# Will this change to a Trainium2 kernel pass its check?

The kernel runs 3 model parts in a row (whispd, granmoe, helium) on the 8 cores of one Trainium2 chip. It is written with Tile and Bass and kept as a source tree under src/, which a build step joins into one file. The check builds it, runs it in the instruction-level simulator with the race detector on, and compares the outputs with a reference. The source before the change passes.

## The change

~~~diff
--- a/src/common/stream.py
+++ b/src/common/stream.py
@@ -1,7 +1,7 @@
 RING = 8
 class Load:
-    def __init__(self, name, dst, src, after=(), ahead=RING):
-        self.name, self.dst, self.src, self.after, self.ahead = name, dst, src, after, ahead
+    def __init__(self, name, dst, src, after=()):
+        self.name, self.dst, self.src, self.after, self.ahead, self.gap = name, dst, src, after, RING, 0
 def slot(k, i):
     return k.sem(f"stream.{i % RING}")
 def complete(k, engine, i):
@@ -14,6 +14,8 @@
             if before >= 0:
                 complete(k, k.sp, before)
         k.sp.dma_start(out=load.dst, in_=load.src).then_inc(slot(k, i), 16)
+        for _ in range(load.gap):
+            k.sp.nop()
 def need(k, engine, index, name):
     complete(k, engine, index[name])
 
--- a/src/granmoe/experts.py
+++ b/src/granmoe/experts.py
@@ -55,11 +55,11 @@
     hidden(k, 0)
     for e in range(1, EXPERTS):
         products(k, e, ORDERS[e][:4], index)
-        if e < 3:
-            fold.matrix(k, e + 1, 0, index)
-        turned(k, e - 1)
-        if e < 3:
-            fold.matrix(k, e + 1, 1, index)
+        for m in (0, 1):
+            if m == 1:
+                turned(k, e - 1)
+            if e == 1:
+                fold.matrix(k, 3, m, index)
         products(k, e, ORDERS[e][4:], index)
         hidden(k, e)
         down(k, e - 1, index)
--- a/src/pace.py
+++ b/src/pace.py
@@ -1,17 +1,11 @@
 STEPS = (
-    ("wco.0", 5, ()),
-    ("wco.3", 3, ()),
-    ("wup.0", 8, (("kv.vals", 6),)),
-    ("wu0.4", 3, ()),
-    ("wd0.2", 8, (("cross.mix_t", 1),)),
-    ("wu1.0", 3, ()),
-    ("wd1.0", 8, (("mlp.part", 2),)),
-    ("wd1.2", 8, (("hand.act", 1), ("hand.dve", 1))),
+    ("wco.0", 5, 3),
+    ("wg0.0", 5, 8),
+    ("k_cache.0", 8, 0),
 )
 def set(loads):
-    steps, ahead = {name: (n, after) for name, n, after in STEPS}, loads[0].ahead
+    steps, (ahead, gap) = {name: (n, gap) for name, n, gap in STEPS}, (loads[0].ahead, 0)
     for load in loads:
-        ahead, after = steps.pop(load.name, (ahead, ()))
-        load.ahead, load.after = ahead, (*after, *load.after)
+        load.ahead, load.gap = ahead, gap = steps.pop(load.name, (ahead, gap))
     assert not steps, steps
 
--- a/src/schedule.py
+++ b/src/schedule.py
@@ -119,6 +119,7 @@
     handover.scatter(k)
     fold.expert(k, 1, index)
     handover.emit(k)
+    fold.expert(k, 2, index)
 def granmoe(k, index):
     cache.zeros(k)
     exchange.blank_elsewhere(k, k.t.y0_rest, k.t.y1, k.t.y2)
~~~

## Review

The diff removes every after-wait that src/pace.py set on the loads. This look opens src/common/stream.py: how are load.after and load.ahead turned into waits before a dma_start?

~~~text
$ cat -n src/common/stream.py | sed -n '1,60p'
1	RING = 8
2	class Load:
3	    def __init__(self, name, dst, src, after=(), ahead=RING):
4	        self.name, self.dst, self.src, self.after, self.ahead = name, dst, src, after, ahead
5	def slot(k, i):
6	    return k.sem(f"stream.{i % RING}")
7	def complete(k, engine, i):
8	    engine.wait_ge(slot(k, i), 16 * (i // RING + 1))
9	def issue(k, loads, first=0, end=None):
10	    for i, load in list(enumerate(loads))[first:end]:
11	        for name, count in load.after:
12	            k.sp.wait_ge(k.sem(name), count)
13	        for before in sorted({i - load.ahead, i - RING}):
14	            if before >= 0:
15	                complete(k, k.sp, before)
16	        k.sp.dma_start(out=load.dst, in_=load.src).then_inc(slot(k, i), 16)
17	def need(k, engine, index, name):
18	    complete(k, engine, index[name])
~~~

The diff drops the after lists of src/pace.py and the ahead parameter of Load. This look greps the whole of src/: who builds Load objects, with which after or ahead arguments, and where are the pace and the stream invoked?

~~~text
$ grep -rnE 'Load\(|after|ahead|pace|stream\.|fold\.' src
src/pace.py:12:    steps, ahead = {name: (n, after) for name, n, after in STEPS}, loads[0].ahead
src/pace.py:14:        ahead, after = steps.pop(load.name, (ahead, ()))
src/pace.py:15:        load.ahead, load.after = ahead, (*after, *load.after)
src/schedule.py:1:from src import pace
src/schedule.py:15:    pace.set(every)
src/schedule.py:23:    stream.issue(k, every, 0, 1)
src/schedule.py:25:    stream.issue(k, every, 1)
src/schedule.py:107:    fold.expert(k, 0, index)
src/schedule.py:120:    fold.expert(k, 1, index)
src/common/arena.py:2:from types import SimpleNamespace
src/common/arena.py:21:    t = SimpleNamespace()
src/common/stream.py:3:    def __init__(self, name, dst, src, after=(), ahead=RING):
src/common/stream.py:4:        self.name, self.dst, self.src, self.after, self.ahead = name, dst, src, after, ahead
src/common/stream.py:6:    return k.sem(f"stream.{i % RING}")
src/common/stream.py:11:        for name, count in load.after:
src/common/stream.py:13:        for before in sorted({i - load.ahead, i - RING}):
src/common/context.py:1:from types import SimpleNamespace
src/common/context.py:17:        self.at = SimpleNamespace(
src/whispd/out_proj.py:18:def gather(k, name, src, out, after):
src/whispd/out_proj.py:19:    wait(k, k.pool, after)
src/whispd/loads.py:24:    return [Load(f"{dst}.{i}", w[:, n * i : n * i + n, :], src[:, n * i : n * i + n, :]) for i in range(pieces)]
src/whispd/loads.py:27:    mem = [Load(f"mem.{a}", k.t.mem[:, a:b, :], mem[:, a:b, :]) for a, b in ((0, 1), (1, 3), (3, 6))]
src/whispd/loads.py:29:    down = [Load(f"wdown.{m}", k.t.wdown[:, m, :], down[:, m, :]) for m in range(6)]
src/whispd/loads.py:31:        Load("x", k.t.x[0:96], k.ins["whispd_x"].rearrange("(p r) d -> r p d", p=2)),
src/granmoe/experts.py:59:            fold.matrix(k, e + 1, 0, index)
src/granmoe/experts.py:62:            fold.matrix(k, e + 1, 1, index)
src/granmoe/loads.py:16:                out += [Load(f"{short}{e}.{s + c}", dst[:, s + c : s + c + 2, :], rows[:, c : c + 2, :]) for c in range(0, n, 2)]
src/granmoe/loads.py:18:        out += [Load(f"wd{e}.{c}", dst[:, c, :], rows[:, c, :]) for c in range(4)]
src/helium/loads.py:15:        out += [Load(f"{name}_cache.{n}", dst[:, 8 * n : 8 * n + 8, :], src[:, 8 * n : 8 * n + 8, :], READ_OUT) for n in range(3)]
src/helium/loads.py:25:            out.append(Load(f"w{name}_h.{i}", dst[:, h, c : c + n, :], src[:, h, c : c + n, :], READ_OUT))
src/helium/loads.py:26:    after, src = (*READ_OUT2, ("x2", 16)), k.ins["helium_w_o"].rearrange("(j p) n -> p j n", p=128)
src/helium/loads.py:27:    out += [Load(f"woh.{i}", t.woh[:, 4 * i : 4 * i + 4, :], src[:, 4 * i : 4 * i + 4, :], after) for i in range(4)]
~~~

The grep answers that src/helium/loads.py passes after lists, which the new pace leaves in place, and that whispd and granmoe loads carry none. This look follows the Load and pace.set lines into src/schedule.py: what is the load order?

~~~text
$ cat -n src/schedule.py | sed -n '1,80p'
1	from src import pace
2	from src.common import consts, exchange, stream, tables, vectors, warm
3	from src.common.order import wait
4	from src.granmoe import combine, experts, fold
5	from src.granmoe import loads as granmoe_loads
6	from src.granmoe import tokens as granmoe_tokens
7	from src.helium import attend, cache, output
8	from src.helium import loads as helium_loads
9	from src.helium import qkv as helium_qkv
10	from src.helium import tokens as helium_tokens
11	from src.whispd import biases, cross_attn, cross_kv, cross_q, handover, loads, mlp, norms, out_proj, qkv, self_attn
12	NORM = 28
13	def emit(k):
14	    every = loads.weights(k) + granmoe_loads.weights(k) + helium_loads.caches(k) + helium_loads.weights(k)
15	    pace.set(every)
16	    index = {load.name: i for i, load in enumerate(every)}
17	    enter(k, every)
18	    whispd(k, index)
19	    granmoe(k, index)
20	    helium(k, index)
21	    settle(k)
22	def enter(k, every):
23	    stream.issue(k, every, 0, 1)
24	    vectors.fetch(k, k.sp, "gain", loads.group(k, "gain"))
25	    stream.issue(k, every, 1)
26	    tables.logs(k)
27	    k.locate()
28	    vectors.fetch(k, k.pool, "keys", loads.group(k, "keys"))
29	    consts.emit(k)
30	    consts.below_keys(k, 0, 3)
31	    vectors.fetch(k, k.pool, "values", loads.group(k, "values"))
32	    vectors.fetch(k, k.pool, "out", loads.below_x(k))
33	    exchange.meet(k)
34	    for name in ("cross", "mlp"):
35	        vectors.fetch(k, k.pool, name, loads.group(k, name))
36	    vectors.fetch(k, k.pool, "granmoe", granmoe_loads.vectors(k))
37	    vectors.fetch(k, k.pool, "helium", helium_loads.vectors(k))
38	def whispd(k, index):
39	    self_attention(k, index)
40	    cross_attention(k, index)
41	    feed_forward(k, index)
42	def self_attention(k, index):
43	    t = k.t
44	    wait(k, k.pe, ("consts.pool", 1), ("consts.dve", 2))
45	    warm.spin(k, 30, bank=3)
46	    norms.statistics(k, index)
47	    norms.normalize(k)
48	    cross_kv.turned(k, 0, index)
49	    cross_kv.lifted(k, 0)
50	    norms.first_gains(k)
51	    qkv.seed(k)
52	    biases.keys(k)
53	    norms.turn_in(k)
54	    cross_kv.product_keys(k, 0, index)
55	    cross_kv.keys_copied(k, 0)
56	    consts.below_keys(k, 3, 8)
57	    cross_kv.product_values(k, 0, index)
58	    cross_kv.values_copied(k, 0)
59	    qkv.queries(k, index)
60	    qkv.keys(k, index)
61	    cross_kv.turned(k, 1, index)
62	    cross_kv.lifted(k, 1)
63	    self_attn.scores(k)
64	    self_attn.maxima(k)
65	    consts.below_keys(k, 8, 12)
66	    qkv.values(k, index)
67	    self_attn.rows(k)
68	    biases.values(k)
69	    self_attn.shift(k)
70	    self_attn.mix(k)
71	    cross_kv.product_keys(k, 1, index)
72	    self_attn.turned(k)
73	    cross_kv.keys_copied(k, 1)
74	    out_proj.gather(k, "heads", t.mix_t, t.mix_all, ("self.dve", 7))
75	    source_tiles(k, index)
76	    out_proj.project(k, "heads", index, "wo", t.mix_all)
77	def source_tiles(k, index):
78	    for i in range(1, 6):
79	        if i < 5:
80	            cross_kv.turned(k, i + 1, index)
~~~

The same grep showed the fold.expert lines at src/schedule.py 107 and 120. This look opens their surroundings: what stands between the two folds and the run of the experts?

~~~text
$ cat -n src/schedule.py | sed -n '81,150p'
81	            cross_kv.lifted(k, i + 1)
82	        if i > 1:
83	            cross_kv.product_keys(k, i, index)
84	            cross_kv.keys_copied(k, i)
85	        cross_kv.product_values(k, i, index)
86	        cross_kv.values_copied(k, i)
87	        if i == 2:
88	            out_proj.seed_x(k, index)
89	        if i == 3:
90	            cross_kv.piece(k, 0)
91	            cross_q.seed(k)
92	            norms.other_gains(k)
93	    cross_kv.piece(k, 1)
94	def cross_attention(k, index):
95	    t = k.t
96	    wait(k, k.pe, ("kv.keys", 12))
97	    warm.spin(k, 24, bank=6)
98	    norms.before_cross(k)
99	    cross_q.emit(k, index)
100	    warm.spin(k, 8, bank=6)
101	    cross_attn.emit(k, lambda: out_proj.seed_bias(k))
102	    cross_attn.finish(k)
103	    out_proj.gather(k, "heads2", t.mix_t2, t.mix_all2, ("cross.mix_t", 1))
104	    mlp.seed(k)
105	    warm.spin(k, 36, bank=3)
106	    granmoe_tokens.gain(k)
107	    fold.expert(k, 0, index)
108	    consts.emit_folds(k)
109	    cache.rotation(k)
110	    out_proj.project(k, "heads2", index, "wco", t.mix_all2)
111	def feed_forward(k, index):
112	    warm.spin(k, NORM, bank=3)
113	    norms.before_mlp(k)
114	    tables.gelu(k)
115	    mlp.up(k, index)
116	    mlp.quarter(k)
117	    tables.logs(k)
118	    mlp.down(k, index)
119	    handover.scatter(k)
120	    fold.expert(k, 1, index)
121	    handover.emit(k)
122	def granmoe(k, index):
123	    cache.zeros(k)
124	    exchange.blank_elsewhere(k, k.t.y0_rest, k.t.y1, k.t.y2)
125	    granmoe_tokens.turned(k)
126	    granmoe_tokens.factor(k)
127	    tables.silu(k)
128	    granmoe_tokens.eighth(k)
129	    experts.emit(k, index)
130	    combine.part(k)
131	def helium(k, index):
132	    tables.logs(k)
133	    combine.scatter_helium(k)
134	    cache.keys(k, 0, index)
135	    cache.keys(k, 1, index)
136	    combine.gather_helium(k)
137	    cache.keys(k, 2, index)
138	    warm.spin(k, 16, bank=4)
139	    helium_tokens.emit(k)
140	    combine.scattered(k)
141	    helium_qkv.project(k, index)
142	    helium_qkv.rotate(k)
143	    attend.scores(k)
144	    attend.soft(k)
145	    attend.turned(k)
146	    attend.mix(k, index)
147	    combine.output(k)
148	    output.residual(k)
149	    warm.spin(k, 12, bank=7)
150	    output.emit(k, index)
~~~

The grep showed Load lines with READ_OUT and READ_OUT2 in src/helium/loads.py, which the new pace keeps. This look reads them: which waits guard the k_cache and later loads, and which destinations do they write?

~~~text
$ cat -n src/helium/loads.py | sed -n '1,40p'
1	from src.common.stream import Load
2	READ_OUT = (("kv.pv", 6),)
3	READ_OUT2 = (("cq.pe", 1), ("heads2.pe", 2))
4	def vectors(k):
5	    t = k.t
6	    rows = [(t.hel_gain_in[:].rearrange("p (h c) -> p h c", h=2), k.ins["helium_g_a"].rearrange("(h p c) -> p h c", h=2, c=8))]
7	    for out, name in ((t.cos_in, "cos"), (t.sin_in, "sin")):
8	        src = k.ins["helium_" + name].rearrange("o i -> i o")
9	        rows += [(out[odd:128:2, :], src) for odd in (0, 1)]
10	    return rows
11	def caches(k):
12	    out = []
13	    for name in ("k", "v"):
14	        src, dst = k.ins[f"helium_{name}_past"].rearrange("b o s e -> s (b o) e"), getattr(k.t, name + "_cache")
15	        out += [Load(f"{name}_cache.{n}", dst[:, 8 * n : 8 * n + 8, :], src[:, 8 * n : 8 * n + 8, :], READ_OUT) for n in range(3)]
16	    return out
17	def weights(k):
18	    t, out = k.t, []
19	    for name, pieces in (("q", 4), ("k", 2), ("v", 2)):
20	        src = k.ins["helium_w_" + name].rearrange("(h p c) n -> p h c n", h=2, c=8)
21	        dst = getattr(t, f"w{name}_h")[:].rearrange("p (h c) n -> p h c n", h=2)
22	        n = 16 // pieces
23	        for i in range(pieces):
24	            h, c = divmod(n * i, 8)
25	            out.append(Load(f"w{name}_h.{i}", dst[:, h, c : c + n, :], src[:, h, c : c + n, :], READ_OUT))
26	    after, src = (*READ_OUT2, ("x2", 16)), k.ins["helium_w_o"].rearrange("(j p) n -> p j n", p=128)
27	    out += [Load(f"woh.{i}", t.woh[:, 4 * i : 4 * i + 4, :], src[:, 4 * i : 4 * i + 4, :], after) for i in range(4)]
28	    return out
~~~

Placement of the load destinations decides whether a lost wait is a hazard. This look greps src/ for the tile placement calls and the arena.

~~~text
$ grep -rnE 'arena|plan|place|Tile\(|at\(' src
src/main.py:2:from src.common import arena
src/main.py:3:from src.common import plan as shared
src/main.py:6:from src.granmoe import plan as granmoe_plan
src/main.py:8:from src.helium import plan as helium_plan
src/main.py:10:from src.whispd import plan as whispd_plan
src/main.py:15:    slab, banks = arena.slab(nc)
src/main.py:17:        k = Context(tc, ins, psum, shared.PLACES + whispd_plan.PLACES + granmoe_plan.PLACES + helium_plan.PLACES)
src/common/arena.py:20:def place(nc, placings):
src/common/arena.py:23:        tensor = nc.alloc_sbuf_tensor_at(name, list(shape), dtype, offset=FIRST + REGIONS[region][0] + at)
src/common/consts.py:3:HIDDEN = -float(2**100)
src/common/plan.py:1:from src.common.arena import lay
src/common/context.py:2:from src.common import arena
src/common/context.py:8:        self.t = arena.place(nc, placings)
src/common/context.py:9:        self.ps, self.pb = arena.banks(psum)
src/whispd/cross_kv.py:51:        (flat(t.keys_c[0:E, OWN + lo : OWN + hi]), flat(t.keys_c[0:E, lo:hi])),
src/whispd/plan.py:1:from src.common import plan as shared
src/whispd/plan.py:2:from src.common.arena import lay
src/granmoe/plan.py:1:from src.common.arena import lay
src/granmoe/plan.py:3:from src.whispd import plan as before
src/build.py:3:The modules import each other as usual, by full path: "from src.common.arena import place", "from src.common import arena".
src/build.py:20:    return SRC.parent / (module.replace(".", "/") + ".py")
src/build.py:47:        self.prefix = "" if name == "src.main" else name.removeprefix("src.").replace(".", "_") + "__"
src/build.py:181:    def place(name):
src/build.py:186:                place(x)
src/build.py:191:            place(name)
src/build.py:195:        where.append((len(out), name.replace(".", "/") + ".py"))
src/helium/plan.py:1:from src.common.arena import lay
src/helium/plan.py:3:from src.granmoe import plan as before
src/helium/plan.py:4:from src.whispd import plan as whispd
~~~

The readings showed that k_cache and the helium weights wait for kv.pv 6, and woh.* for cq.pe 1, heads2.pe 2 and x2 16, whereas wup.0 now loses kv.vals 6. The placement grep pointed to src/helium/plan.py. This look asks: where do the k_cache, w*_h and woh tiles lie?

~~~text
$ cat -n src/helium/plan.py | sed -n '1,60p'
1	from src.common.arena import lay
2	from src.common.kinds import BF16, F32
3	from src.granmoe import plan as before
4	from src.whispd import plan as whispd
5	STREAM, _ = lay("stream", 0, [
6	    ("wq_h", [128, 16, 256], BF16),
7	    ("wk_h", [128, 16, 128], BF16),
8	    ("wv_h", [128, 16, 128], BF16),
9	    ("k_cache", [128, 24, 128], BF16),
10	    ("v_cache", [128, 24, 128], BF16),
11	    ("woh", [128, 16, 256], BF16),
12	    ("keys_t", [128, 24, 130], BF16),
13	    ("q_sparse", [128, 1560], BF16),
14	    ("x2_in", [24, 1024], BF16),
15	    ("x2", [24, 1024], BF16),
16	    ("mix_ht", [128, 2, 24], BF16),
17	    ("mix_hall", [128, 16, 24], BF16),
18	    ("y_t", [128, 2, 24], BF16),
19	    ("y_own", [24, 256], BF16),
20	    ("y2", [24, 8, 256], BF16),
21	])
22	CONSTS, _ = lay("consts", before.CONSTS_END, [
23	    ("hel_gain_in", [128, 16], BF16),
24	    ("hel_gain", [128, 16], F32),
25	    ("cos_in", [128, 1], BF16),
26	    ("sin_in", [128, 1], BF16),
27	    ("turn_by", [128, 4], F32),
28	    ("turned_cos", [128, 128], BF16),
29	    ("turn_all", [128, 128], BF16),
30	])
31	LOW, LOW_END = lay("state", before.LOW_END, [
32	    ("h_h", [128, 16, 24], BF16),
33	    ("squares", [128, 192], BF16),
34	    ("hel_rstd", [128, 24], F32),
35	    ("qk_t", [128, 72], BF16),
36	    ("v_t", [128, 24], BF16),
37	    ("v_new", [24, 128], BF16),
38	    ("hel_max", [64, 1], F32),
39	    ("hel_sum", [64, 1], F32),
40	    ("weights", [64, 129], F32),
41	    ("shares", [64, 129], BF16),
42	    ("shares_t", [128, 24, 2], BF16),
43	    ("newest", [64, 24], BF16),
44	    ("newest_t", [24, 24, 2], BF16),
45	    ("ones_all", [128, 128], BF16),
46	])
47	assert LOW_END <= whispd.AT["keys_c"]
48	PLACES = STREAM + CONSTS + LOW
~~~

Hazards so far: weight loads that overwrite live tiles after the lost waits, a blocked stream, and a fold.expert(k, 2) placed early or on other engines. This look opens src/whispd/plan.py, shown by the grep: which tiles share bytes with wup, wdown and the other load destinations?

~~~text
$ cat -n src/whispd/plan.py | sed -n '1,70p'
1	from src.common import plan as shared
2	from src.common.arena import lay
3	from src.common.kinds import BF16, F32
4	STREAM, _ = lay("stream", 0, [
5	    ("wq", [128, 6, 192], BF16),
6	    ("wk", [128, 6, 192], BF16),
7	    ("wv", [128, 6, 192], BF16),
8	    ("mem", [128, 6, 768], BF16),
9	    ("wck", [128, 6, 192], BF16),
10	    ("wcv", [128, 6, 192], BF16),
11	    ("wo", [128, 6, 768], BF16),
12	    ("wcq", [128, 6, 192], BF16),
13	    ("wco", [128, 6, 768], BF16),
14	    ("wup", [128, 6, 768], BF16),
15	    ("wdown", [128, 6, 768], BF16),
16	])
17	CONSTS, CONSTS_END = lay("consts", shared.END, [
18	    ("rows", [1, 3456], BF16),
19	    ("gains_in", [128, 36], BF16),
20	    ("gains", [128, 36], F32),
21	    ("k_bias", [128, 2, 3], F32),
22	    ("v_bias", [128, 2, 192], BF16),
23	])
24	STATE, STATE_END = lay("state", 0, [
25	    ("x", [97, 2, 768], BF16),
26	    ("xn", [96, 2, 768], BF16),
27	    ("h_t", [128, 6, 192], BF16),
28	    ("ln_stats", [96, 2, 2, 6], F32),
29	    ("ln_mean", [96, 2, 2], F32),
30	    ("ln_rstd", [96, 2], F32),
31	    ("ln_shift", [96, 1], F32),
32	    ("neg", [96, 3], BF16),
33	    ("neg9", [96, 9], F32),
34	    ("inverse", [96, 3], F32),
35	    ("queries", [128, 3, 96], BF16),
36	    ("keys", [128, 3, 192], BF16),
37	    ("values", [96, 2, 3, 65], BF16),
38	    ("probs", [96, 2, 288], BF16),
39	    ("mixed", [96, 192], BF16),
40	    ("mix_t", [32, 576], BF16),
41	    ("mix_all", [128, 6, 96], BF16),
42	    ("queries_c", [128, 3, 96], BF16),
43	    ("keys_c", [128, 12, 3, 128], BF16),
44	    ("values_c", [128, 12, 208], BF16),
45	    ("mem_t", [128, 2, 6, 128], BF16),
46	    ("mix_t2", [32, 576], BF16),
47	    ("mix_all2", [128, 6, 96], BF16),
48	    ("slices", [96, 768], BF16),
49	    ("y0", [128, 768], BF16),
50	])
51	AT = {name: at for name, _, _, _, at in STATE}
52	OVER_X, _ = lay("state", AT["x"], [("probs_c", [128, 3, 12, 96], BF16)])
53	OVER_PROBS, _ = lay("state", AT["x"], [("quarter_x", [96, 768], F32)])
54	OVER_KEYS, _ = lay("state", AT["keys_c"], [
55	    ("hid_t", [128, 6, 96], BF16),
56	    ("part", [96, 768], BF16),
57	])
58	OWN, OVER_END = lay("state", AT["keys_c"] + 7680, [("own", [24, 768], BF16)])
59	AT |= {name: at for name, _, _, _, at in OVER_KEYS}
60	assert OVER_END <= AT["values_c"]
61	OVER_MEM, _ = lay("state", AT["mem_t"] + 1536, [("y0_rest", [64, 768], BF16)])
62	PLACES = STREAM + CONSTS + STATE + OWN + OVER_MEM + OVER_X + OVER_PROBS + OVER_KEYS
~~~

The same grep showed src/granmoe/plan.py, which imports the whispd plan. This look asks: where do the expert weights and the fold outputs lie, and over which earlier tiles, now that wd0.2, wd1.0 and wd1.2 lose their semaphore waits and wu0.4 and wu1.0 their ahead of 3?

~~~text
$ cat -n src/granmoe/plan.py | sed -n '1,60p'
1	from src.common.arena import lay
2	from src.common.kinds import BF16, F32
3	from src.whispd import plan as before
4	EXPERTS, _ = lay("experts", 0, [(f"{n}{e}", [128, 4, 1024] if n == "wd" else [128, 8, 512], BF16) for e in range(4) for n in ("wg", "wu", "wd")])
5	CONSTS, CONSTS_END = lay("consts", before.CONSTS_END, [
6	    ("moe_gain_in", [128, 8], BF16),
7	    ("moe_gain", [128, 8], F32),
8	    ("gates", [128, 4], BF16),
9	    ("gated", [128, 4], F32),
10	    ("moe_squares", [128, 2], F32),
11	    ("moe_sum", [128, 1], F32),
12	    ("moe_rstd", [128, 1], F32),
13	])
14	LOW, LOW_END = lay("state", 0, [
15	    ("h_m", [128, 6, 128], BF16),
16	    ("eighth", [128, 1024], BF16),
17	    ("silu", [128, 2, 512], F32),
18	    ("hidden", [128, 2, 512], BF16),
19	    ("scratch", [128, 768], BF16),
20	])
21	assert LOW_END <= before.AT["keys_c"]
22	HIGH, HIGH_END = lay("state", before.AT["keys_c"], [
23	    ("hidden_t", [128, 2, 4, 128], BF16),
24	    ("part_m", [128, 1024], BF16),
25	    ("y1_own", [16, 1024], BF16),
26	])
27	assert HIGH_END <= before.AT["keys_c"] + 7680
28	FAR, FAR_END = lay("state", before.AT["values_c"], [
29	    ("y1_in", [128, 1024], BF16),
30	    ("y1", [128, 1024], BF16),
31	    ("x2_own", [3, 1024], BF16),
32	])
33	assert FAR_END <= before.AT["mem_t"] + 1536
34	FOLD, _ = lay("state", before.STATE_END, [("repeat", [128, 2, 512], BF16)])
35	PLACES = EXPERTS + CONSTS + LOW + HIGH + FAR + FOLD
~~~

The diff puts fold.expert(k, 2, index) directly after handover.emit. This look greps the lines of src/granmoe/fold.py, which the import in src/schedule.py names: which engines, banks, semaphores and counts does a fold use, and does it depend on the order of the experts?

~~~text
$ grep -rnE . src/granmoe/fold.py
1:from src.common.kinds import ADD, FN, MUL
2:from src.common.order import wait
3:from src.common.stream import need
4:from src.granmoe.loads import block
5:REPEAT = 6
6:def matrix(k, e, m, index):
7:    t, w = k.t, ("wg", "wu")[m]
8:    rows = getattr(t, f"{w}{e}")
9:    need(k, k.act, index, f"{w}{e}.{block(REPEAT)}")
10:    need(k, k.dve, index, f"{w}{e}.{block(0)}")
11:    for c in (0, 1):
12:        n = 4 * e + 2 * m + c
13:        gain = lambda slot: t.moe_gain[:, slot : slot + 1]
14:        wait(k, k.act, ("moe.fd", max(n - 1, 0)), ("moe.gain", 1))
15:        k.act.activation(out=t.repeat[:, n % 2, :], in_=rows[:, REPEAT + c, :], func=FN.Copy, scale=gain(REPEAT + c)).then_inc(k.sem("moe.fa"), 1)
16:        wait(k, k.dve, ("moe.fa", n + 1), ("moe.gain", 1))
17:        k.dve.scalar_tensor_tensor(out=rows[:, c, :], in0=rows[:, c, :], scalar=gain(c), in1=t.repeat[:, n % 2, :], op0=MUL, op1=ADD).then_inc(k.sem("moe.fd"), 1)
18:def expert(k, e, index):
19:    for m in (0, 1):
20:        matrix(k, e, m, index)
~~~

The folds keep one numbering, n = 4e+2m+c, so e = 2 before e = 3 stays ordered. The plans put wo at stream bytes 20736-29952, k_cache at 16384-22528 and v_cache at 22528-28672. src/schedule.py line 76 emits the wo projection after source_tiles. This look asks: when does src/whispd/out_proj.py read wo, and behind which wait?

~~~text
$ cat -n src/whispd/out_proj.py | sed -n '1,60p'
1	from src.common import exchange
2	from src.common.kinds import ds
3	from src.common.matmul import chain, row
4	from src.common.order import wait
5	from src.common.stream import need
6	from src.whispd.config import B_CO, ROWS
7	HALVES = ((0, 0, 512), (1, 512, 768))
8	def seed_x(k, index):
9	    need(k, k.pe, index, "x")
10	    wait(k, k.pe, ("vec.out", 32), ("consts.pool", 4), ("bias.dve", 3), ("kv.keys", 4))
11	    x = k.t.x[:].rearrange("q p d -> q (p d)")
12	    for bank, lo, hi in HALVES:
13	        chain(k.pe, k.ps[bank][0:ROWS, 0 : hi - lo], [(k.t.seat[:], x[:, ds(k.at.pe_half + lo, hi - lo)])], opens=True)
14	def seed_bias(k):
15	    wait(k, k.pe, ("vec.mlp", 80), ("ln_c.dve", 5), ("ln_c.act", 3))
16	    for bank, lo, hi in HALVES:
17	        row(k.pe, k.ps[bank][0:ROWS, 0 : hi - lo], k.t.ones[0:1, 0:96], k.t.rows[0:1, B_CO + lo : B_CO + hi])
18	def gather(k, name, src, out, after):
19	    wait(k, k.pool, after)
20	    exchange.within_half(k, name, lambda g, member: (out[32 * g : 32 * g + 32].rearrange("p j q -> p (j q)"), src[:]))
21	def project(k, name, index, weights, mixed):
22	    w = getattr(k.t, weights)
23	    for i in range(6):
24	        need(k, k.pe, index, f"{weights}.{i}")
25	    exchange.landed(k, k.pe, name, exchange.WITHIN)
26	    for bank, lo, hi in HALVES:
27	        chain(k.pe, k.ps[bank][0:ROWS, 0 : hi - lo], [(mixed[:, j, :], w[:, j, lo:hi]) for j in range(6)]).then_inc(k.sem(name + ".pe"), 1)
28	def residual(k, name):
29	    return [(k.ps[bank][0:ROWS, 0 : hi - lo], lo, [(name + ".pe", bank + 1)]) for bank, lo, hi in HALVES]
~~~

The cache loads wait only for the listed kv.pv 6 and for earlier loads. This look greps the whole of src/: who increments kv.pv, cross.mix_t and hand.act, who issues on k.sp, and does anything else place a wait on k.sp?

~~~text
$ grep -rnE 'kv\.pv|cross\.mix_t|hand\.act|mlp\.part|k\.sp\b|READ_OUT|\.nop\(' src
src/pace.py:6:    ("wd0.2", 8, (("cross.mix_t", 1),)),
src/pace.py:8:    ("wd1.0", 8, (("mlp.part", 2),)),
src/pace.py:9:    ("wd1.2", 8, (("hand.act", 1), ("hand.dve", 1))),
src/schedule.py:24:    vectors.fetch(k, k.sp, "gain", loads.group(k, "gain"))
src/schedule.py:103:    out_proj.gather(k, "heads2", t.mix_t2, t.mix_all2, ("cross.mix_t", 1))
src/common/stream.py:12:            k.sp.wait_ge(k.sem(name), count)
src/common/stream.py:15:                complete(k, k.sp, before)
src/common/stream.py:16:        k.sp.dma_start(out=load.dst, in_=load.src).then_inc(slot(k, i), 16)
src/whispd/cross_attn.py:100:    k.dve.tensor_copy(out=t.mix_t2[:], in_=k.pb[2][0:32, 0:576]).then_inc(k.sem("cross.mix_t"), 1)
src/whispd/cross_kv.py:22:    wait(k, k.act, ("kv.turned", i + 1), ("kv.pv", max(i - 1, 0)))
src/whispd/cross_kv.py:38:    chain(k.pe, k.ps[VALUES[i]][:, 0:192], [(mem_t[:, c, :], t.wcv[:, c, :]) for c in range(6)], opens=True).then_inc(k.sem("kv.pv"), 1)
src/whispd/cross_kv.py:43:    wait(k, k.act, ("kv.pv", i + 1))
src/whispd/handover.py:19:    wait(k, k.pool, ("mlp.part", 2))
src/whispd/handover.py:30:    k.act.copy(out=t.own[:, 0:512], in_=k.ps[2][0:OWN, :]).then_inc(k.sem("hand.act"), 1)
src/whispd/handover.py:33:    wait(k, k.pool, ("hand.act", 1), ("hand.dve", 1))
src/whispd/mlp.py:47:        k.dve.tensor_tensor(out=t.part[:, lo:hi], in0=k.ps[6 + bank][0:ROWS, 0 : hi - lo], in1=t.quarter_x[:, lo:hi], op=ADD).then_inc(k.sem("mlp.part"), 1)
src/granmoe/tokens.py:16:    wait(k, k.pe, ("hand.act", 1), ("hand.dve", 1))
src/granmoe/experts.py:16:            wait(k, k.pe, ("mlp.act", 2), ("mlp.part", 2))
src/helium/loads.py:2:READ_OUT = (("kv.pv", 6),)
src/helium/loads.py:3:READ_OUT2 = (("cq.pe", 1), ("heads2.pe", 2))
src/helium/loads.py:15:        out += [Load(f"{name}_cache.{n}", dst[:, 8 * n : 8 * n + 8, :], src[:, 8 * n : 8 * n + 8, :], READ_OUT) for n in range(3)]
src/helium/loads.py:25:            out.append(Load(f"w{name}_h.{i}", dst[:, h, c : c + n, :], src[:, h, c : c + n, :], READ_OUT))
src/helium/loads.py:26:    after, src = (*READ_OUT2, ("x2", 16)), k.ins["helium_w_o"].rearrange("(j p) n -> p j n", p=128)
~~~

The grep lists stream.py and vectors.fetch as the users of k.sp and puts kv.pv in cross_kv.py line 38. out_proj.py lines 23-27 show wo read on k.pe behind its loads and the heads landing, with increments of heads.pe that the cache loads do not await. Left open: the happens-before rule of the race detector was not read. Does the check report a race on wo?

## Verdict

1. The change drops the STEPS waits on k.sp, adds nops, and moves the folds of experts 2 and 3 earlier. 2. Stream layout, bytes per partition: whispd wo is 20736-29952; helium k_cache is 16384-22528 and v_cache 22528-28672. k_cache.2 starts at 16384 + 4096 = 20480, so it and the three v_cache loads overwrite wo. 3. wo is read on k.pe in out_proj.project (lines 23-27), emitted at schedule.py 76, after source_tiles. The sixth kv.pv increment (cross_kv.py 38) comes from product_values(5) inside source_tiles, ahead of that read. READ_OUT, kv.pv 6, therefore does not cover it. 4. Before, k.sp waited at wd0.2 for cross.mix_t 1, set in cross attention after the wo projection, and for mlp.part and hand.act later. These stood ahead of the caches and closed the hazard. 5. Now stream.py waits on k.sp only for earlier loads and load.after; nops order nothing. No heads.pe wait precedes the cache loads. 6. woh (28672-36864), over wo, wcq and wco, keeps cq.pe 1 and heads2.pe 2, so it is closed. Expert weights have their own region. 7. Folds keep n = 4e+2m+c in order, and the loads they need stand before the caches, so no cycle was seen. 8. The lost order weighs most: a write of wo unordered with its PE read. The detector likely reports it even if the transfer comes late; its rule was not read.

Forecast: data race.

## The check

~~~text
tile_stack_whispd_granmoe_helium.py: 47 modules, 1650 lines
E   concourse.bass_interp.WorkerRaceCondition: Worker process crashed during simulation: 5 (exit code 1), 8 (exit code 1)
E   Worker 5 raised bass_rust.RaceCondition: Single-core race (core 4)
E   READ(timed_kernel/wo_111) without proper synchronization with prior op WRITE(timed_kernel/k_cache_186) that updates stream.4 to 176, but this READ only waited on stream.4 >= 32. The prior op is SDMA packets on HWDGE queue of SP (qSPDynamicHW) engines 0,1,2,3,4,5,6,7,8,9,10,11,12,13,14,15 (#86 on engine 0).
E   Prior Instruction I-891 :  SP DMACopy wait:S[stream.4]>=160 out=[dt.bfloat16@timed_kernel/k_cache_186_set+2048:[[3072, 128], [128, 8], [1, 128]]] in=[dt.bfloat16@helium_k_past_set+262144:[[128, 128], [16384, 8], [1, 128]]] queue=qSPDynamicHW mode=Copy oob_is_err=True cce_op=AluOpType.bypass single_packet=False ant_dge_precooked=True  update:S[stream.4]+=16 layer=timed_kernel
E   Current Instruction I-7122 :  PE Matmult wait:S[heads]>=32 out=[dt.float32@banks_set:[[4096, 96], [1, 512]]] in=[dt.bfloat16@timed_kernel/wo_111_set:[[4608, 128], [1, 512]], dt.bfloat16@timed_kernel/mix_all_137_set:[[576, 128], [1, 96]]] start_tensor_calc=False stop_tensor_calc=False tile_size=(128, 128) tile_position=(0, 0)  layer=timed_kernel
E   Prior WRITE AP: PhysicalAccessPattern(ap=[[3072, 128], [128, 8], [1, 128]], offset=2048, dtype=dt.bfloat16, dynamic_ap_info=None, memref='timed_kernel/k_cache_186', memsetref='timed_kernel/k_cache_186_set', shape_register=None, bass_ap=None)
E   Current READ AP: PhysicalAccessPattern(ap=[[4608, 128], [1, 512]], offset=0, dtype=dt.bfloat16, dynamic_ap_info=None, memref='timed_kernel/wo_111', memsetref='timed_kernel/wo_111_set', shape_register=None, bass_ap=None)
E   Shadow view of prior WRITE:504
E   Shadow view of current READ:523
E   Prior Instruction Traceback:
E     File "test_sim_stack_whispd_granmoe_helium.py", line 1161, in test_tile_stack_whispd_granmoe_helium
E       _rtest()
E     File "test_sim_stack_whispd_granmoe_helium.py", line 867, in test_tile_stack_whispd_granmoe_helium
E       _ret = tile_stack_whispd_granmoe_helium_kernel(tc, ins, outs)
E     File "src/main.py:19, in tile_stack_whispd_granmoe_helium_kernel
E       schedule__emit(k)
E     File "src/schedule.py:17, in schedule__emit
E       schedule__enter(k, every)
E     File "src/schedule.py:25, in schedule__enter
E       common_stream__issue(k, every, 1)
E     File "src/common/stream.py:16, in common_stream__issue
E       k.sp.dma_start(out=load.dst, in_=load.src).then_inc(common_stream__slot(k, i), 16)
E   Current Instruction Traceback:
E     File "test_sim_stack_whispd_granmoe_helium.py", line 1161, in test_tile_stack_whispd_granmoe_helium
E       _rtest()
E     File "test_sim_stack_whispd_granmoe_helium.py", line 867, in test_tile_stack_whispd_granmoe_helium
E       _ret = tile_stack_whispd_granmoe_helium_kernel(tc, ins, outs)
E     File "src/main.py:19, in tile_stack_whispd_granmoe_helium_kernel
E       schedule__emit(k)
E     File "src/schedule.py:18, in schedule__emit
E       schedule__whispd(k, index)
E     File "src/schedule.py:39, in schedule__whispd
E       schedule__self_attention(k, index)
E     File "src/schedule.py:76, in schedule__self_attention
E       whispd_out_proj__project(k, "heads", index, "wo", t.mix_all)
E     File "src/whispd/out_proj.py:27, in whispd_out_proj__project
E       common_matmul__chain(k.pe, k.ps[bank][0:whispd_config__ROWS, 0 : hi - lo], [(mixed[:, j, :], w[:, j, lo:hi]) for j in range(6)]).then_inc(k.sem(name + ".pe"), 1)
E     File "src/common/matmul.py:4, in common_matmul__chain
E       last = pe.matmul(out, lhsT=lhs_t, rhs=rhs, start=opens and i == 0, stop=i == len(pairs) - 1, skip_group_check=True)
E   caused by RuntimeError: in instruction I-7122: OpDebugInfo(OpDebugInfoData { op_name: None, tensorizer_id: None, filename: Some("tile_stack_whispd_granmoe_helium.py"), lineno: Some(238), bass_funcname: Some("common_matmul__chain"), kernel_name: Some("test_tile_stack_whispd_granmoe_helium:timed_kernel"), 
E   (The other workers' errors are in this exception's `raised`, and on stderr.)
1 failed
~~~

## Finding the cause

The check named the race: the PE read of wo from out_proj.py line 27 is unordered with the SP load that writes k_cache bytes from stream.py line 16. The pace waits may also have ordered compute writes that lie over whispd weights, since keys_t is placed at 36864-43104. This look asks: behind which waits does src/helium/cache.py write them?

~~~text
$ cat -n src/helium/cache.py | sed -n '1,70p'
1	from src.common.kinds import ADD, FREE, MUL
2	from src.common.order import wait
3	from src.common.stream import need
4	from src.common.transpose import turn
5	from src.helium.config import E
6	GROUP = 8
7	def zeros(k):
8	    wait(k, k.pool, ("mlp.down", 2))
9	    for i, (tensor, value) in enumerate(((k.t.q_sparse, 0.0), (k.t.ones_all, 1.0))):
10	        wait(k, k.pool, ("cache.zero", i))
11	        k.pool.memset(tensor[:], value).then_inc(k.sem("cache.zero"), 1)
12	def rotation(k):
13	    t, dve, d = k.t, k.dve, k.sem("rot.dve")
14	    even, odd = slice(0, 127, 2), slice(1, 128, 2)
15	    wait(k, dve, ("vec.helium", 80))
16	    dve.tensor_copy(out=t.hel_gain[:], in_=t.hel_gain_in[:]).then_inc(d, 1)
17	    dve.tensor_reduce(out=t.turn_by[:, 0:1], in_=t.ident[:, even], axis=FREE, op=ADD).then_inc(d, 1)
18	    dve.tensor_copy(out=t.turn_by[:, 3:4], in_=t.cos_in[:]).then_inc(d, 1)
19	    dve.wait_ge(d, 3)
20	    dve.tensor_scalar(out=t.turn_by[:, 1:2], in0=t.turn_by[:, 0:1], scalar1=2.0, scalar2=-1.0, op0=MUL, op1=ADD).then_inc(d, 1)
21	    dve.wait_ge(d, 4)
22	    dve.tensor_tensor(out=t.turn_by[:, 2:3], in0=t.turn_by[:, 1:2], in1=t.sin_in[:], op=MUL).then_inc(d, 1)
23	    dve.tensor_scalar(out=t.turned_cos[:], in0=t.ident[:], scalar1=t.turn_by[:, 3:4], scalar2=None, op0=MUL).then_inc(d, 1)
24	    dve.wait_ge(d, 6)
25	    for out, src in ((even, odd), (odd, even)):
26	        dve.scalar_tensor_tensor(out=t.turn_all[:, out], in0=t.ident[:, src], scalar=t.turn_by[:, 2:3], in1=t.turned_cos[:, out], op0=MUL, op1=ADD).then_inc(d, 1)
27	def keys(k, n, index):
28	    t, bank = k.t, k.pb[5 + n]
29	    need(k, k.pe, index, f"k_cache.{n}")
30	    turn(k.pe, [(bank[:, E * i : E * i + E], t.k_cache[:, GROUP * n + i, :]) for i in range(GROUP)], t.ident).then_inc(k.sem("cache.turned"), 1)
31	    engine = k.act if n == 1 else k.dve
32	    wait(k, engine, ("cache.turned", n + 1), ("mlp.down", 2))
33	    copy = engine.copy if n == 1 else engine.tensor_copy
34	    copy(out=t.keys_t[:, GROUP * n : GROUP * n + GROUP, 0:E], in_=bank[:, :].rearrange("e (b s) -> e b s", b=GROUP)).then_inc(k.sem("cache.copied" if n == 1 else "cache.copied_dve"), 1)
~~~

The race report names a read that waited for heads and no heads.pe wait on the SP side. This look greps the whole of src/ for the readers of the whispd weight tiles: on which engine does each read of mem, wck, wcv and wo happen?

~~~text
$ grep -rnE 't\.(wq|wk|wv|mem|wck|wcv|wo|wup|wdown|wcq)\b|\.pe"|"w(q|k|v|o|co)"' src
src/schedule.py:76:    out_proj.project(k, "heads", index, "wo", t.mix_all)
src/schedule.py:110:    out_proj.project(k, "heads2", index, "wco", t.mix_all2)
src/common/prenorm.py:43:                last.then_inc(k.sem(name + ".pe"), 1)
src/common/prenorm.py:44:    k.dve.wait_ge(k.sem(name + ".pe"), 1)
src/common/prenorm.py:48:    k.act.wait_ge(k.sem(name + ".pe"), 2)
src/whispd/cross_q.py:20:            last = chain(k.pe, out, [(t.wcq[:, c, cols], t.h_t[:, c, 0:96])])
src/whispd/cross_q.py:21:    last.then_inc(k.sem("cq.pe"), 1)
src/whispd/cross_q.py:22:    k.act.wait_ge(k.sem("cq.pe"), 1)
src/whispd/cross_kv.py:19:    turn(k.pe, [(k.pb[7][:, c * 128 : c * 128 + 128], t.mem[:, i, c:768:6]) for c in range(6)], t.ident).then_inc(k.sem("kv.turned"), 1)
src/whispd/cross_kv.py:31:        last = chain(k.pe, out, [(t.wck[:, c, cols], mem_t[:, c, :]) for c in range(6)], opens=n == 0)
src/whispd/cross_kv.py:38:    chain(k.pe, k.ps[VALUES[i]][:, 0:192], [(mem_t[:, c, :], t.wcv[:, c, :]) for c in range(6)], opens=True).then_inc(k.sem("kv.pv"), 1)
src/whispd/handover.py:27:        chain(k.pe, k.ps[2 + bank][0:OWN, 0 : hi - lo], [(t.fold24[:], t.slices[:, lo:hi])], opens=True).then_inc(k.sem("hand.pe"), 1)
src/whispd/handover.py:29:    wait(k, k.act, ("hand.pe", 1))
src/whispd/handover.py:31:    wait(k, k.dve, ("hand.pe", 2))
src/whispd/mlp.py:25:            last = chain(k.pe, _hidden(k, m), [(t.wup[:, c, 128 * m : 128 * m + 128], t.h_t[:, c, 0:96])])
src/whispd/mlp.py:43:            last = chain(k.pe, k.ps[6 + bank][0:ROWS, 0 : hi - lo], [(t.hid_t[:, m, :], t.wdown[:, m, lo:hi])])
src/whispd/biases.py:11:    last.then_inc(k.sem("bias.pe"), 1)
src/whispd/biases.py:12:    wait(k, dve, ("bias.pe", 1))
src/whispd/biases.py:21:    last.then_inc(k.sem("bias.pe"), 1)
src/whispd/biases.py:22:    wait(k, k.dve, ("bias.pe", 2))
src/whispd/plan.py:5:    ("wq", [128, 6, 192], BF16),
src/whispd/plan.py:6:    ("wk", [128, 6, 192], BF16),
src/whispd/plan.py:7:    ("wv", [128, 6, 192], BF16),
src/whispd/plan.py:11:    ("wo", [128, 6, 768], BF16),
src/whispd/plan.py:13:    ("wco", [128, 6, 768], BF16),
src/whispd/self_attn.py:18:        last.then_inc(k.sem("self.pe"), 1)
src/whispd/self_attn.py:21:    done, dve = k.sem("self.pe"), k.sem("self.dve")
src/whispd/self_attn.py:28:    done = k.sem("self.pe")
src/whispd/self_attn.py:37:    done = k.sem("self.pe")
src/whispd/self_attn.py:51:    done = k.sem("self.pe")
src/whispd/self_attn.py:58:    wait(k, k.dve, ("self.pe", 6), ("bias.dve", 3))
src/whispd/self_attn.py:62:    t, done = k.t, k.sem("self.pe")
src/whispd/out_proj.py:27:        chain(k.pe, k.ps[bank][0:ROWS, 0 : hi - lo], [(mixed[:, j, :], w[:, j, lo:hi]) for j in range(6)]).then_inc(k.sem(name + ".pe"), 1)
src/whispd/out_proj.py:29:    return [(k.ps[bank][0:ROWS, 0 : hi - lo], lo, [(name + ".pe", bank + 1)]) for bank, lo, hi in HALVES]
src/whispd/loads.py:27:    mem = [Load(f"mem.{a}", k.t.mem[:, a:b, :], mem[:, a:b, :]) for a, b in ((0, 1), (1, 3), (3, 6))]
src/whispd/loads.py:29:    down = [Load(f"wdown.{m}", k.t.wdown[:, m, :], down[:, m, :]) for m in range(6)]
src/whispd/loads.py:35:        *_rows(k, "wq", "w_q"),
src/whispd/loads.py:36:        *_rows(k, "wk", "w_k"),
src/whispd/loads.py:38:        *_rows(k, "wv", "w_v"),
src/whispd/loads.py:40:        *_rows(k, "wo", "w_o", 6),
(82 lines in all)
~~~

The placement lists put keys_t, q_sparse, x2_in and further helium tiles on stream bytes of wco, wup and wdown. This look greps src/ for their uses: which engines write these tiles, and in which files?

~~~text
$ grep -rnE 'keys_t|q_sparse|x2_in|t\.x2\b|mix_ht|mix_hall|y_own|t\.y2\b' src
src/main.py:21:        nc.sync.dma_start(out=y2[:, :], in_=k.t.y2[:].rearrange("b r c -> b (r c)"))
src/schedule.py:125:    exchange.blank_elsewhere(k, k.t.y0_rest, k.t.y1, k.t.y2)
src/schedule.py:155:    sent = {"meet": 16, "heads": within, "kv.in0": 16, "kv.in1": 16, "heads2": within, "slices": within, "x2_in": 16, "x2": 16, "y1_in": 16, "mix_h": 16, "y1": 8}
src/granmoe/combine.py:14:    exchange.scatter(k, "x2_in", k.t.x2_in[:], k.t.part_m[1:49:2, :], "R (S i) c -> S (R i) c")
src/granmoe/combine.py:17:    exchange.landed(k, k.pe, "x2_in")
src/granmoe/combine.py:20:        chain(k.pe, k.ps[n][0:3, :], [(t.fold3[:], t.x2_in[:, 512 * n : 512 * n + 512])], opens=True).then_inc(k.sem("x2.pe"), 1)
src/granmoe/combine.py:26:    exchange.gather(k, "x2", t.x2[:], t.x2_own[:], "R i c -> S (R i) c")
src/helium/tokens.py:10:    turn(k.pe, [(k.pb[2][:, B * c : B * c + B], t.x2[:, c:1024:CHUNKS]) for c in range(CHUNKS)], t.ident).then_inc(k.sem("hel.pe"), 1)
src/helium/output.py:13:        chain(k.pe, k.ps[6][:, B * m : B * m + B], [(t.x2[:, ds(k.at.pe_column + 128 * m, 128)], t.ident[0:B, 0:B])], opens=m == 0)
src/helium/output.py:20:        last = chain(k.pe, k.ps[6][:, B * m : B * m + B], [(t.woh[:, j, 128 * m : 128 * m + 128], t.mix_hall[:, j, :]) for j in range(16)])
src/helium/output.py:27:    k.dve.tensor_copy(out=t.y_own[:], in_=k.pb[5][0:B, 0:256]).then_inc(k.sem("hel.dve"), 1)
src/helium/output.py:29:    exchange.to_root(k, "y2", lambda rank: (t.y2[:, rank, :], t.y_own[:]))
src/helium/plan.py:12:    ("keys_t", [128, 24, 130], BF16),
src/helium/plan.py:13:    ("q_sparse", [128, 1560], BF16),
src/helium/plan.py:14:    ("x2_in", [24, 1024], BF16),
src/helium/plan.py:16:    ("mix_ht", [128, 2, 24], BF16),
src/helium/plan.py:17:    ("mix_hall", [128, 16, 24], BF16),
src/helium/plan.py:19:    ("y_own", [24, 256], BF16),
src/helium/cache.py:9:    for i, (tensor, value) in enumerate(((k.t.q_sparse, 0.0), (k.t.ones_all, 1.0))):
src/helium/cache.py:34:    copy(out=t.keys_t[:, GROUP * n : GROUP * n + GROUP, 0:E], in_=bank[:, :].rearrange("e (b s) -> e b s", b=GROUP)).then_inc(k.sem("cache.copied" if n == 1 else "cache.copied_dve"), 1)
src/helium/attend.py:12:    chain(k.pe, out, [(t.q_sparse[:, PAIRS * b : PAIRS * b + PAIRS], t.keys_t[:, b, 0:KEYS]) for b in range(B)], opens=True).then_inc(k.sem("hel.pe"), 1)
src/helium/attend.py:51:    k.dve.tensor_copy(out=t.mix_ht[:], in_=k.ps[4][:, 0 : G * B].rearrange("e (b g) -> e g b", g=G)).then_inc(k.sem("hel.dve"), 1)
src/helium/attend.py:53:    exchange.gather(k, "mix_h", t.mix_hall[:].rearrange("p (r g) b -> p r (g b)", g=G), t.mix_ht[:].rearrange("p g b -> p (g b)"), "R p c -> S p R c")
src/helium/qkv.py:44:    k.dve.tensor_scalar(out=sparse(t.q_sparse), in0=queries, scalar1=SCALE, scalar2=None, op0=MUL).then_inc(k.sem("hel.dve"), 1)
src/helium/qkv.py:46:    k.act.copy(out=t.keys_t[:, :, E], in_=k.ps[7][:, 0:B]).then_inc(k.sem("hel.act"), 1)
~~~

The printed output details the race on core 4 and lists worker 8 (core 7) as crashed too, with its error elsewhere. This look greps check.log for every race line: does each worker report the same pair of tiles, k_cache and wo?

~~~text
$ grep -rnE 'RaceCondition|without proper sync' check.log
33:bass_rust.RaceCondition: Single-core race (core 7)
97:bass_rust.RaceCondition: Single-core race (core 4)
157:E   concourse.bass_interp.WorkerRaceCondition: Worker process crashed during simulation: 5 (exit code 1), 8 (exit code 1)
158:E   Worker 5 raised bass_rust.RaceCondition: Single-core race (core 4)
159:E   READ(timed_kernel/wo_111) without proper synchronization with prior op WRITE(timed_kernel/k_cache_186) that updates stream.4 to 176, but this READ only waited on stream.4 >= 32. The prior op is SDMA packets on HWDGE queue of SP (qSPDynamicHW) engines 0,1,2,3,4,5,6,7,8,9,10,11,12,13,14,15 (#86 on engine 0).
~~~

The grep of check.log shows a RaceCondition on cores 4 and 7 and the pair k_cache and wo for core 4 alone, and cache.py shows its writes of keys_t and q_sparse behind mlp.down 2. The folds of experts 2 and 3 also moved in the diff. This look asks: which moe.fd counts do the products of src/granmoe/experts.py await, and does the moved fold order still meet them?

~~~text
$ cat -n src/granmoe/experts.py | sed -n '1,72p'
1	from src.common import exchange
2	from src.common.kinds import FN, MUL
3	from src.common.matmul import chain
4	from src.common.order import wait
5	from src.common.stream import need
6	from src.common.transpose import turn
7	from src.granmoe import fold, tokens
8	from src.granmoe.config import EXPERTS
9	from src.granmoe.loads import block
10	ORDERS = (tokens.ORDER, *((2, 3, 4, 5, 0, 1),) * (EXPERTS - 1))
11	def products(k, e, slots, index):
12	    t, ring, order = k.t, e % 2, ORDERS[e]
13	    seen = {(w, block(slot)) for w in ("wg", "wu") for slot in order[: order.index(slots[0])]}
14	    for slot in slots:
15	        if e == 0:
16	            wait(k, k.pe, ("mlp.act", 2), ("mlp.part", 2))
17	            tokens.ready(k, k.pe, slot)
18	        if slot == 0:
19	            wait(k, k.pe, ("moe.fd", 4 * e + 4))
20	        for w, bank, done, used in (("wg", 4, "moe.g", "moe.silu"), ("wu", 6, "moe.u", "moe.hid")):
21	            if slot == order[0] and e >= 2:
22	                wait(k, k.pe, (used, e - 1))
23	            if (w, block(slot)) not in seen:
24	                need(k, k.pe, index, f"{w}{e}.{block(slot)}")
25	                seen.add((w, block(slot)))
26	            last = k.pe.matmul(k.ps[bank + ring][:, :], lhsT=t.h_m[:, slot, :], rhs=getattr(t, f"{w}{e}")[:, slot, :], start=slot == order[0], stop=slot == order[-1], skip_group_check=True)
27	            if slot == order[-1]:
28	                last.then_inc(k.sem(done), 1)
29	def hidden(k, e):
30	    t, ring = k.t, e % 2
31	    wait(k, k.act, ("moe.g", e + 1), ("moe.hid", max(e - 1, 0)), ("moe.rs", 2))
32	    k.act.activation(out=t.silu[:, ring, :], in_=k.ps[4 + ring][:, :], func=FN.Silu, scale=t.moe_rstd[:, 0:1]).then_inc(k.sem("moe.silu"), 1)
33	    wait(k, k.dve, ("moe.u", e + 1), ("moe.silu", e + 1), ("moe.t", max(e - 1, 0)), ("moe.gated", 1))
34	    k.dve.scalar_tensor_tensor(out=t.hidden[:, ring, :], in0=k.ps[6 + ring][:, :], scalar=t.gated[:, e : e + 1], in1=t.silu[:, ring, :], op0=MUL, op1=MUL).then_inc(k.sem("moe.hid"), 1)
35	def turned(k, e):
36	    t, ring = k.t, e % 2
37	    wait(k, k.pe, ("moe.hid", e + 1), ("moe.hid_t", max(e - 1, 0)))
38	    turn(k.pe, [(k.pb[2 + ring][:, 128 * c : 128 * c + 128], t.hidden[:, ring, c:512:4]) for c in range(4)], t.ident).then_inc(k.sem("moe.t"), 1)
39	    wait(k, k.dve, ("moe.t", e + 1))
40	    if e == 0:
41	        exchange.left(k, k.dve, *((name, exchange.WITHIN) for name in ("slices", "heads", "heads2")))
42	    k.dve.tensor_copy(out=t.hidden_t[:, ring], in_=k.pb[2 + ring][:, 0:512].rearrange("f (c t) -> f c t", c=4)).then_inc(k.sem("moe.hid_t"), 1)
43	def down(k, e, index):
44	    t = k.t
45	    wait(k, k.pe, ("moe.hid_t", e + 1))
46	    for n in (0, 1):
47	        for c in range(4):
48	            if n == 0:
49	                need(k, k.pe, index, f"wd{e}.{c}")
50	            last = chain(k.pe, k.ps[n][:, :], [(t.hidden_t[:, e % 2, c, :], getattr(t, f"wd{e}")[:, c, 512 * n : 512 * n + 512])], opens=e == 0 and c == 0)
51	        if e == EXPERTS - 1:
52	            last.then_inc(k.sem("moe.y"), 1)
53	def emit(k, index):
54	    products(k, 0, ORDERS[0], index)
55	    hidden(k, 0)
56	    for e in range(1, EXPERTS):
57	        products(k, e, ORDERS[e][:4], index)
58	        for m in (0, 1):
59	            if m == 1:
60	                turned(k, e - 1)
61	            if e == 1:
62	                fold.matrix(k, 3, m, index)
63	        products(k, e, ORDERS[e][4:], index)
64	        hidden(k, e)
65	        down(k, e - 1, index)
66	    turned(k, EXPERTS - 1)
67	    down(k, EXPERTS - 1, index)
~~~

The products wait for moe.fd 4e + 4 and the moved folds keep their order n = 4e+2m+c, so those lines show no lost fold order. The grep of the tile reads is cut at 40 of 82 lines but shows those of mem, wck, wcv, wup and wdown on k.pe. Does a heads.pe 2 wait on the cache and helium weight loads let the check pass?

The message names the PE read of wo (out_proj.py 27, emitted at schedule.py 76) and the SP load of k_cache (stream.py 16), with element offset 2048, so k_cache.2, at stream bytes 16384 + 2 * 2048 = 20480 to 22528; wo begins at 20736. That load waits for kv.pv 6 (helium/loads.py 2), which PE increments in source_tiles before the wo matmuls; it may thus overwrite wo before they read it. In the old pace.py the wait for cross.mix_t 1 at wd0.2 stood ahead of it on k.sp, and project("heads") comes before cross attention. The change removed that wait from STEPS. The v_cache loads, at 22528-28672, lie open to the same hazard. The two wo chains each increment heads.pe, so heads.pe 2 marks the end of the reads.

~~~diff
--- a/src/helium/loads.py
+++ b/src/helium/loads.py
@@ -1,5 +1,5 @@
 from src.common.stream import Load
-READ_OUT = (("kv.pv", 6),)
+READ_OUT = (("kv.pv", 6), ("heads.pe", 2))
 READ_OUT2 = (("cq.pe", 1), ("heads2.pe", 2))
 def vectors(k):
     t = k.t
~~~

The race on wo should be gone, since each k_cache and v_cache load now stands behind both wo chains. PE needs no cache load before that point, so a deadlock is unlikely. keys_t and q_sparse have their own mlp.down 2 waits, and woh keeps heads2.pe 2. The check likely passes.

~~~text
tile_stack_whispd_granmoe_helium.py: 47 modules, 1650 lines
Relative error of output 0 in the simulator: 4.685e-03
Relative error of output 1 in the simulator: 5.063e-03
Relative error of output 2 in the simulator: 6.052e-03
1 passed
~~~

## Why

The change removed the waits of src/pace.py for cross.mix_t 1, mlp.part 2 and hand.act 1, which stood on k.sp ahead of the cache loads. k_cache.2 then relied on kv.pv 6, whose last increment comes in source_tiles, before out_proj.project reads wo on k.pe. k_cache.2 covers stream bytes 20480-22528 and wo begins at 20736. The check raised RaceCondition on cores 4 and 7; the printed pair, k_cache and wo, is core 4's. Adding heads.pe 2 to READ_OUT made the check pass; the runs do not isolate the v_cache loads, which also overlap wo. In these runs, loading k_cache over wo failed with only kv.pv 6 and earlier loads awaited, and held when k.sp had first waited for a semaphore raised after the wo matmuls, such as cross.mix_t 1 or heads.pe 2.

Read before the verdict: src/common/stream.py:1-60, src/schedule.py:1-80, src/schedule.py:81-150, src/helium/loads.py:1-40, src/helium/plan.py:1-60, src/whispd/plan.py:1-70, src/granmoe/plan.py:1-60, src/whispd/out_proj.py:1-60.
